# Will this change to a Trainium2 kernel pass its check?

The kernel runs 3 model parts in a row (ast, sdxl, stablelm) on the 8 cores of one Trainium2 chip. It is written with Tile and Bass and kept as a source tree under src/, which a build step joins into one file. The check builds it, runs it in the instruction-level simulator with the race detector on, and compares the outputs with a reference. The source before the change passes.

## The change

~~~diff
--- a/src/ast/attention.py
+++ b/src/ast/attention.py
@@ -3,10 +3,12 @@
 from src.common.mlp import Norm, share
 from src.common.qkv import GROUPS, Split, kqv
 from src.common.residual import project
-def qkv(k, p, i, x, pieces, filler):
+def qkv(k, p, i, x, pieces, filler, after_share=None):
     cols = p.cols
-    norm = Norm(CHUNKS, EPS, lambda c: cols.get(("g_a", i), c), lambda c: cols.get(("b_a", i), c), on_act=2, groups=GROUPS)
-    share(k, p, norm, x, pieces, filler, buffer=p.hTq)
+    g, b = (lambda c, key=key: p.early.get((key, i), c) for key in ("g_a", "b_a"))
+    share(k, p, Norm(CHUNKS, EPS, g, b, on_act=2, groups=GROUPS), x, pieces, filler, buffer=p.hTq)
+    if after_share:
+        after_share()
     k.warm(5, k.arena.banks[5])
     for tally, mark in p.h_ready:
         tally.wait(k.nc.tensor, mark)
@@ -17,7 +19,7 @@
     k.loaded(f"b_o{i}", nc.vector)
     m = k.dve.tick(nc.vector.tensor_tensor(p.xb[:, :WIDTH], p.x[:, :WIDTH], p.wide_of("b_o", i), op=ALU.add))
     tally, mark = p.got["mix"]
-    k.stream.window((60, 61)[i], (tally, mark))
+    k.stream.window((40, 38)[i], (tally, mark))
     tally.wait(nc.tensor, mark)
     return project(k, p, f"ast{i}_o", p.mix_in, CHUNKS, PIECES, k.arena.banks[0:2], m)
 
--- a/src/ast/layer.py
+++ b/src/ast/layer.py
@@ -5,27 +5,35 @@
 from src.common.consts import clear_qk, zero_row
 from src.common.dims import CORES, OWN
 from src.sdxl import memory
-def run(k, p, warm, constants, sdxl):
+def run(k, p, warm, more_loads, stages, sdxl):
     nc = k.nc
-    clear_qk(k, p.Q, p.K, p.V)
     loaded = k.loaded("x", nc.vector)
     pieces = [(0, 384, *loaded), (384, WIDTH, *loaded)]
-    k.warm(14, k.arena.banks[5])
-    p.cols.turn(k.arena.banks[0])
+    k.warm(8, k.arena.banks[5])
+    p.early.turn(k.arena.banks[0])
+    def first_steps():
+        p.cols.turn(k.arena.banks[6])
+        clear_qk(k, p.Q, p.K, p.V)
+        p.x_mark = k.dve.tick(nc.vector.tensor_copy(p.x[:, :WIDTH], p.x_in[:]))
     for i in range(LAYERS):
         x = p.x_in if i == 0 else p.x
         p.ones = zero_row(k, p.Q) if i else 0
-        qkv(k, p, i, x, pieces, warm)
         if i == 0:
-            p.x_mark = k.dve.tick(nc.vector.tensor_copy(p.x[:, :WIDTH], p.x_in[:]))
+            qkv(k, p, i, x, pieces, warm, first_steps)
+        else:
+            qkv(k, p, i, x, pieces, lambda: (memory.turn(k, sdxl), k.warm(5, k.arena.banks[5])))
         v_bias = lambda u, i=i: p.cols.by_layer("b_v", i, u // 2)
-        attend(k, p, HEADS, window=(31, 31)[i], before=constants if i == 1 else None, v_bias=v_bias)
+        attend(k, p, HEADS, window=(31, 31)[i], v_bias=v_bias)
         if i == 0:
-            p.more_loads()
+            more_loads()
         pieces = out(k, p, i)
         if i == 1:
             sdxl.load_wide(k, ("b_o",))
-        pieces = mlp(k, p, i, pieces, i == LAYERS - 1, warm, (lambda: memory.send(k, sdxl)) if i == 1 else None)
+        if i == 0:
+            pieces = mlp(k, p, i, pieces, False, warm)
+        else:
+            between = {4 * (n + 1): stage for n, stage in enumerate(stages)}
+            pieces = mlp(k, p, i, pieces, True, lambda: memory.keys_values(k, sdxl), lambda: memory.send(k, sdxl), between)
     return pieces
 def gather(k, p, y0_all):
     k.dve.wait(k.nc.gpsimd, p.x_mark)
--- a/src/ast/mlp.py
+++ b/src/ast/mlp.py
@@ -1,7 +1,7 @@
 from src.ast.config import CHUNKS, EPS, OWN_BLOCKS, PIECES
 from src.common.dims import ALU, OWN
 from src.common.mlp import Mlp, Norm, biased, hidden, share
-def mlp(k, p, i, pieces, last, filler, after_share=None):
+def mlp(k, p, i, pieces, last, filler, after_share=None, between={}):
     cols = p.cols
     norm = Norm(CHUNKS, EPS, lambda c: cols.get(("g_m", i), c), lambda c: cols.get(("b_m", i), c), on_act=2, groups=(((0,), None), ((1,), "pair")))
     c = Mlp(
@@ -19,7 +19,7 @@
     if after_share:
         after_share()
     xb_mark = biased(k, p, c)
-    hidden(k, p, c)
+    hidden(k, p, c, between)
     sibling(k, p, i)
     return own(k, p, i, xb_mark, p.y0 if last else p.x)
 def product(k, p, i, group, bank, at, cols, stop):
--- a/src/ast/plan.py
+++ b/src/ast/plan.py
@@ -5,15 +5,19 @@
 from src.common.dims import BF16, DIE, F32, HEAD, OWN, P, UNIT
 from src.common.stream import Entry, Side, rows
 from src.common.tally import Slot
-COLUMN_KEYS = ("g_a", "b_a", "g_m", "b_m", "b_up")
+EARLY_KEYS = ("g_a", "b_a")
+COLUMN_KEYS = ("g_m", "b_m", "b_up")
 WIDE_KEYS = ("b_o", "b_down")
 OWN_HEADS = HEADS.units * HEAD
+def early_columns(k):
+    parts = [(key, k.ins[f"ast_{key}"].rearrange("l n -> (l n)")) for key in EARLY_KEYS]
+    return Columns(k, "ast_early", KEPT + KEPT_PLAN["cols"][0], parts, SHARED + SHARED_PLAN["scratch"][0])
 def columns(k):
     parts = [(key, k.ins[f"ast_{key}"].rearrange("l n -> (l n)")) for key in COLUMN_KEYS]
     b_k, b_q, b_v = (k.ins[f"ast_b_{key}"] for key in "kqv")
     parts.append(("b_kq", [(0, 0, b_k[:, 0:P]), (2, 0, b_k[:, P:]), (2, HEAD, b_q[:, :HEAD]), (4, 0, b_q[:, HEAD:])]))
     parts.append(("b_v", [(0, 0, b_v[:, 0:P]), (2, 0, b_v[:, P:]), (2, HEAD, b_v[:, :HEAD])]))
-    return Columns(k, "ast", KEPT + KEPT_PLAN["cols"][0], parts, SHARED + SHARED_PLAN["scratch"][0])
+    return Columns(k, "ast", KEPT + KEPT_PLAN["cols"][0] + 96, parts, SHARED + SHARED_PLAN["scratch"][0] + 256)
 def weights(k):
     out = []
     for i in range(LAYERS):
@@ -47,7 +51,7 @@
         self.part = a.shared("ast_part", [OWN, WIDTH], BF16)
         self.sums_in = a.shared("ast_sums", [OWN, WIDTH], BF16)
         self.got = {}
-        self.cols = columns(k)
+        self.early, self.cols = early_columns(k), columns(k)
     def wide_of(self, key, layer, cols=WIDTH):
         return self.wide[:, WIDE_KEYS.index(key) * 2 + layer, :cols]
     def load_wide(self, k, i, keys=WIDE_KEYS):
--- a/src/common/arena.py
+++ b/src/common/arena.py
@@ -41,13 +41,13 @@
     mixn0=(27008, 384),
     mixn1=(27392, 384),
     ast_hTq=(49920, 4608),
-    sdxl_hTq=(57600, 7680),
+    sdxl_hTq=(54528, 7680),
     scratch=(30336, 2304),
     KTc=(33280, 2560),
     Vs=(27776, 2560),
     Vc=(35840, 3840),
     mem=(57600, 4096),
-    memT=(61696, 4096),
+    memT=(62208, 4096),
     q2=(7680, 3840),
     PTc=(39680, 3840),
     mix_tok=(27904, 2560),
--- a/src/common/consts.py
+++ b/src/common/consts.py
@@ -1,4 +1,4 @@
-from src.common.dims import ACTF, ALU, BF16, F32, P
+from src.common.dims import ACTF, ALU, BF16, F32, HEAD, P
 def identity(k):
     nc, ident = k.nc, k.ident
     m = k.pool.tick(nc.gpsimd.memset(ident[:], 1.0))
@@ -57,7 +57,7 @@
     nc = k.nc
     k.dve.tick(nc.vector.memset(Q[64:P], 0.0))
     k.dve.tick(nc.vector.memset(K[64:P], 0.0))
-    k.dve.tick(nc.vector.memset(V[:, 0], 1.0))
+    k.dve.tick(nc.vector.memset(V[:, 0, :, :, HEAD:], 1.0))
     k.dve.wait(nc.scalar, k.dve.at)
     k.act.tick(nc.scalar.activation(K[64:65], K[64:65], ACTF.Copy, scale=0.0, bias=1.0))
 def zero_row(k, Q):
--- a/src/common/mlp.py
+++ b/src/common/mlp.py
@@ -33,7 +33,7 @@
 def biased(k, p, c):
     k.loaded(c.wide[0], k.nc.vector)
     return k.dve.tick(k.nc.vector.tensor_tensor(p.xb[:, : c.width], p.x[:, : c.width], c.wide[1], op=ALU.add))
-def hidden(k, p, c):
+def hidden(k, p, c, between={}):
     nc, banks = k.nc, k.arena.banks
     unit = 0
     k.warm(5, banks[5])
@@ -49,6 +49,8 @@
         n = len(slots)
         cols = slice(slots[0] * OWN, (slots[-1] + 1) * OWN)
         for m in range(c.blocks):
+            if unit in between:
+                between[unit]()
             out = p.hid[:, m, cols]
             for i, name in enumerate(names):
                 bank = banks[(len(names) * unit + i) % 6]
--- a/src/schedule.py
+++ b/src/schedule.py
@@ -22,10 +22,11 @@
     a = ast_plan.Plan(k)
     s = sdxl_plan.Plan(k, a)
     q = lm_plan.Plan(k, s)
-    with section(k, "ast"):
+    with section(k, "ast_sdxl", apart=(y0_all,), late=lambda: hand_over(k, y0_all, "y0", ranks=(0,))):
         k.stream.add(stream_order(k, a, s, q))
+        k.stream.window(9)
+        a.early.load(nc.scalar)
         a.cols.load(nc.scalar)
-        k.stream.window(17)
         q.load_table(k)
         k.start_warm()
         identity(k)
@@ -33,23 +34,16 @@
         memory.constants(k, s)
         def warm():
             k.warm(10, k.arena.banks[5])
-        def constants():
-            memory.turn(k, s)
-            s.cols.turn(k.arena.banks[5])
-            lm_plan.constants(k, q, *k.arena.banks[4:6])
-            memory.keys_values(k, s)
         def more_loads():
             s.cols.load(nc.sync)
             q.cols.load(nc.sync)
             q.load_angles(k)
-        a.more_loads = more_loads
-        pieces = ast.run(k, a, warm, constants, s)
-    with section(k, "sdxl_attention", apart=(y0_all,), late=lambda: hand_over(k, y0_all, "y0", ranks=(0,))):
-        pieces = sdxl.attention(k, s, a.y0, pieces, a.x_mark, lambda: ast.gather(k, a, y0_all))
+        stages = [lambda: s.cols.turn(k.arena.banks[6]), *lm_plan.constants(k, q, *k.arena.banks[6:8])]
+        pieces = ast.run(k, a, warm, more_loads, stages, s)
+        sdxl.attention(k, s, a.y0, pieces, a.x_mark, lambda: ast.gather(k, a, y0_all))
     store(tc, outs[0], y0_all)
-    with section(k, "sdxl"):
-        pieces = sdxl.rest(k, s, pieces, lambda: lm.clear(k, q))
-    with section(k, "lm_norm", apart=(y1_all,), late=lambda: hand_over(k, y1_all, "y1", ranks=(0,), eng=nc.sync)):
+    with section(k, "sdxl_lm", apart=(y1_all,), late=lambda: hand_over(k, y1_all, "y1", ranks=(0,), eng=nc.sync)):
+        pieces = sdxl.rest(k, s, a.y0, lambda: lm.clear(k, q))
         lm.norm(k, q, pieces)
         sdxl.gather(k, s, y1_all)
     store(tc, outs[1], y1_all)
--- a/src/sdxl/layer.py
+++ b/src/sdxl/layer.py
@@ -12,11 +12,10 @@
     qkv(k, p, y0, pieces)
     gather()
     attend(k, p, HEADS, window=39, before=lambda: memory.spread_values(k, p), gelu=False)
+def rest(k, p, y0, after_share):
     p.load_wide(k, ("b_co", "b_down"))
     memory.clear_q2(k, p)
-    return out(k, p, y0)
-def rest(k, p, pieces, after_share):
-    return mlp(k, p, cross(k, p, pieces), after_share)
+    return mlp(k, p, cross(k, p, out(k, p, y0)), after_share)
 def gather(k, p, y1_all):
     k.dve.wait(k.nc.gpsimd, p.x_mark)
     k.exchange.send("y1", lambda me, to: [(p.y1[:, :], y1_all[me * OWN : (me + 1) * OWN, :])] if to == 0 else [])
--- a/src/sdxl/plan.py
+++ b/src/sdxl/plan.py
@@ -57,7 +57,7 @@
         return self.wide[:, WIDE_KEYS.index(key), :]
     def columns(self, k):
         parts = [(key, k.ins[f"sdxl_{key}"][:]) for key in COLUMN_KEYS]
-        return Columns(k, "sdxl", KEPT + KEPT_PLAN["cols"][0] + 480, parts, SHARED + SHARED_PLAN["scratch"][0] + 256)
+        return Columns(k, "sdxl", KEPT + KEPT_PLAN["cols"][0] + 480, parts, SHARED + SHARED_PLAN["scratch"][0] + 512)
     def memory_items(self, k):
         return [
             Side("mem", lambda: k.side("mem", self.mem[:], k.ins["sdxl_mem"][:, :]), 4096),
--- a/src/sdxl/self_attention.py
+++ b/src/sdxl/self_attention.py
@@ -29,7 +29,7 @@
     k.dve.tick(nc.vector.tensor_tensor(p.xb[:, :WRAP], y0[:, :], bias[:, :WRAP], op=ALU.add))
     m = k.dve.tick(nc.vector.tensor_tensor(p.xb[:, WRAP:], y0[:, : WIDTH - WRAP], bias[:, WRAP:], op=ALU.add))
     tally, mark = p.got["mix"]
-    k.stream.window(39, (tally, mark))
+    k.stream.window(52, (tally, mark))
     tally.wait(nc.tensor, mark)
     ex.sent("y0").wait(nc.vector, ex.sent("y0").at)
     return project(k, p, "sdxl_o", p.mix_in, CHUNKS, PIECES, k.arena.banks[0:4], m)
--- a/src/stablelm/plan.py
+++ b/src/stablelm/plan.py
@@ -44,12 +44,12 @@
         self.y = a.shared("lm_y", [P, 3, OWN_COLS], BF16)
         self.nmb, self.recs = a.kept("nmb", [P, 4, 4], BF16, tag="lm_nmb"), sdxl.maxima[2]
         self.rows = [k.nc.dram_tensor(f"y2_{t}", [n, WIDTH], BF16) for t, (_, n) in enumerate(BLOCKS)]
-        scratch = SHARED + SHARED_PLAN["scratch"][0] + 768
+        scratch = SHARED + SHARED_PLAN["scratch"][0] + 1024
         self.angles = a.put("lm_angles", [P, 2, 3, ROTARY], BF16, scratch)
         self.anglesT = a.put("lm_anglesT", [32, 2, POSITIONS], BF16, scratch + 192)
     def columns(self, k):
         parts = [(key, k.ins[f"stablelm_{key}"][:]) for key in COLUMN_KEYS]
-        return Columns(k, "lm", KEPT + KEPT_PLAN["cols"][0] + 832, parts, SHARED + SHARED_PLAN["scratch"][0] + 512)
+        return Columns(k, "lm", KEPT + KEPT_PLAN["cols"][0] + 832, parts, SHARED + SHARED_PLAN["scratch"][0] + 768)
     def load_angles(self, k):
         queue = k.nc.sync
         for i, key in enumerate(("cos", "sin")):
@@ -62,38 +62,37 @@
         k.loads["lm_table"].tick(k.nc.gpsimd.dma_start(out=self.tables[:], in_=table[:]), 16)
 def constants(k, p, bank_a, bank_b):
     nc, pool = k.nc, nc_pool(k)
-    p.cols.turn(bank_a)
-    first = p.cols.first["b_a"]
-    p.shift_mark = k.dve.tick(nc.vector.tensor_copy(p.shift[:], p.cols.cols[:, first : first + CHUNKS]))
-    k.loaded("lm_angles", nc.tensor)
-    k.loaded("lm_table", nc.tensor)
-    for i in range(2):
-        bank = bank_b
-        bank.claim(nc.tensor)
-        out = bank.ap.bitcast(BF16)
+    def columns():
+        p.cols.turn(bank_b)
+        first = p.cols.first["b_a"]
+        p.shift_mark = k.dve.tick(nc.vector.tensor_copy(p.shift[:], p.cols.cols[:, first : first + CHUNKS]))
+        k.dve.wait(nc.vector, k.dve.tick(nc.vector.memset(p.anglesT[:], 1.0)))
+        pool(lambda: nc.gpsimd.memset(p.masks[:], 0.0))
+        for i, sign in ((0, 1), (1, -1)):
+            pool(
+                lambda: nc.gpsimd.affine_select(
+                    out=p.masks[:, i], in_=p.masks[:, i], pattern=[[-sign, P]], compare_op=ALU.is_ge, fill=NEVER, base=0, channel_multiplier=sign
+                )
+            )
+    def turn(i):
+        k.loaded("lm_angles", nc.tensor)
+        bank_a.claim(nc.tensor)
+        out = bank_a.ap.bitcast(BF16)
         for c in range(3):
             n = min(P, POSITIONS - c * P)
             ins = nc.tensor.transpose(out[:ROTARY, c * P : c * P + n], p.angles[:n, i, c, :], k.ident[:n, :n])
         k.pe.wait(nc.vector, k.pe.tick(ins))
-        if i == 0:
-            m = k.dve.tick(nc.vector.memset(p.anglesT[:], 1.0))
-            k.dve.wait(nc.vector, m)
-        m = k.dve.tick(nc.vector.tensor_copy(p.anglesT[:ROTARY, i, :], out[:ROTARY, :POSITIONS]))
-        bank.give(k.dve)
-        k.dve.wait(nc.tensor, m)
-        bank = bank_a
-        bank.claim(nc.tensor)
-        ins = nc.tensor.matmul(bank.ap[:, :POSITIONS], lhsT=p.tables[:32, P:], rhs=p.anglesT[:, i, :], start=True, stop=True)
+        p.turned_mark = k.dve.tick(nc.vector.tensor_copy(p.anglesT[:ROTARY, i, :], out[:ROTARY, :POSITIONS]))
+        bank_a.give(k.dve)
+    def spread(i):
+        k.loaded("lm_table", nc.tensor)
+        k.dve.wait(nc.tensor, p.turned_mark)
+        bank_b.claim(nc.tensor)
+        ins = nc.tensor.matmul(bank_b.ap[:, :POSITIONS], lhsT=p.tables[:32, P:], rhs=p.anglesT[:, i, :], start=True, stop=True)
         k.pe.wait(nc.vector, k.pe.tick(ins))
-        k.dve.tick(nc.vector.tensor_copy((p.cos, p.sin)[i][:, :POSITIONS], bank.ap[:, :POSITIONS]))
-        bank.give(k.dve)
-    pool(lambda: nc.gpsimd.memset(p.masks[:], 0.0))
-    for i, sign in ((0, 1), (1, -1)):
-        pool(
-            lambda: nc.gpsimd.affine_select(
-                out=p.masks[:, i], in_=p.masks[:, i], pattern=[[-sign, P]], compare_op=ALU.is_ge, fill=NEVER, base=0, channel_multiplier=sign
-            )
-        )
+        k.dve.tick(nc.vector.tensor_copy((p.cos, p.sin)[i][:, :POSITIONS], bank_b.ap[:, :POSITIONS]))
+        bank_b.give(k.dve)
+    return [columns, lambda: turn(0), lambda: (spread(0), turn(1)), lambda: spread(1)]
 def nc_pool(k):
     def run(emit):
         k.pool.wait(k.nc.gpsimd, k.pool.at)
~~~

## Review

The diff narrows the V memset in clear_qk to the columns from HEAD on and moves clear_qk behind share, into first_steps. This read of src/common/consts.py asks which engines write Q, K and V there, and which waits follow those writes.

~~~text
$ cat -n src/common/consts.py | sed -n '1,80p'
1	from src.common.dims import ACTF, ALU, BF16, F32, P
2	def identity(k):
3	    nc, ident = k.nc, k.ident
4	    m = k.pool.tick(nc.gpsimd.memset(ident[:], 1.0))
5	    k.pool.wait(nc.gpsimd, m)
6	    k.pool.tick(
7	        nc.gpsimd.affine_select(
8	            out=ident[:], in_=ident[:], pattern=[[1, P]], compare_op=ALU.is_equal, fill=0.0, base=0, channel_multiplier=-1
9	        )
10	    )
11	    k.ident_mark = k.pool.at
12	class Columns:
13	    def __init__(self, k, name, offset, parts, rows_at):
14	        self.k, self.name, self.parts, self.first = k, f"{name}_cols", parts, {}
15	        total, self.layer_cols = 0, {}
16	        for key, src in parts:
17	            n = max(row + s.shape[0] for row, _, s in src) if isinstance(src, list) else src.shape[-1] // P
18	            self.first[key] = total
19	            self.layer_cols[key] = n // 2
20	            total += n
21	        assert total <= P
22	        self.total = total
23	        self.rows = k.arena.put(f"{name}_rows", [P, P], BF16, rows_at)
24	        self.cols = k.arena.put(f"{name}_cols", [P, total], F32, offset)
25	    def load(self, queue, keys=None):
26	        for key, src in self.parts:
27	            at = self.first[key]
28	            if keys is not None and key not in keys:
29	                continue
30	            if isinstance(src, list):
31	                for row, col, s in src:
32	                    n, m = s.shape
33	                    self.k.side(self.name, self.rows[at + row : at + row + n, col : col + m], s, queue)
34	            else:
35	                n = src.shape[-1] // P
36	                self.k.side(self.name, self.rows[at : at + n, :], src.rearrange("(n p) -> n p", p=P), queue)
37	    def turn(self, bank):
38	        k, nc = self.k, self.k.nc
39	        k.loaded(self.name, nc.tensor)
40	        k.pool.wait(nc.tensor, k.ident_mark)
41	        bank.claim(nc.tensor)
42	        out = bank.ap.bitcast(BF16)[:, : self.total]
43	        m = k.pe.tick(nc.tensor.transpose(out, self.rows[: self.total, :], k.ident[: self.total, : self.total]))
44	        k.pe.wait(nc.vector, m)
45	        m = k.dve.tick(nc.vector.tensor_copy(self.cols[:], out))
46	        bank.give(k.dve)
47	        for eng in (nc.vector, nc.scalar):
48	            k.dve.wait(eng, m)
49	    def by_layer(self, key, layer, n):
50	        at = self.first[key] + 2 * n + layer
51	        return self.cols[:, at : at + 1]
52	    def get(self, key, start=0, n=1):
53	        key, layer = key if key not in self.first else (key, 0)
54	        at = self.first[key] + layer * self.layer_cols[key] + start
55	        return self.cols[:, at : at + n]
56	def clear_qk(k, Q, K, V):
57	    nc = k.nc
58	    k.dve.tick(nc.vector.memset(Q[64:P], 0.0))
59	    k.dve.tick(nc.vector.memset(K[64:P], 0.0))
60	    k.dve.tick(nc.vector.memset(V[:, 0], 1.0))
61	    k.dve.wait(nc.scalar, k.dve.at)
62	    k.act.tick(nc.scalar.activation(K[64:65], K[64:65], ACTF.Copy, scale=0.0, bias=1.0))
63	def zero_row(k, Q):
64	    nc = k.nc
65	    k.pe.wait(nc.gpsimd, k.pe.at)
66	    k.pool.wait(nc.gpsimd, k.pool.at)
67	    return k.pool.tick(nc.gpsimd.memset(Q[64:65], 0.0))
~~~

Lines 56-62 show DVE clearing Q and K from partition 64 and V[:, 0], then ACT writing K[64:65] after a DVE wait; lines 37-48 show turn making vector and scalar wait. The diff hunk of src/ast/attention.py imports kqv and Split from src/common/qkv.py. Which engines read and write Q, K and V there, and behind which waits?

~~~text
$ cat -n src/common/qkv.py | sed -n '1,80p'
1	from src.common.dims import ACTF, ALU, DIE, HEAD, OWN, P, UNIT
2	from src.common.heads import QUARTER, by_chunk, far_plan
3	GROUPS = (((0,), None), ((1,), "pair_a"), ((2, 3), "die_a"))
4	class Split:
5	    def __init__(self, layer, heads, chunks, bias=None):
6	        self.layer, self.heads, self.chunks, self.bias, units = layer, heads, chunks, bias, heads.units
7	        self.contents = [("k", u) for u in range(units)] + [("q", u) for u in range(units)]
8	        self.k_blocks = (units + 1) // 2
9	def kqv(k, p, s):
10	    units, ex, banks, pool = s.heads.units, k.exchange, k.arena.banks, k.nc.gpsimd
11	    kq_banks, v_banks = banks[:units], banks[units : min(8, units + DIE)]
12	    for slots, got in GROUPS:
13	        if got:
14	            tally, mark = p.got[got]
15	            tally.wait(k.nc.tensor, mark)
16	        last = slots is GROUPS[-1][0]
17	        marks = [block(k, p, s, b, slots, kq_banks[b]) for b in range(s.k_blocks)]
18	        if last:
19	            for b, mark in enumerate(marks):
20	                evacuate(k, p, s, b, kq_banks[b], mark)
21	            if "past" in p.got:
22	                tally, mark = p.got["past"]
23	                tally.wait(pool, mark)
24	            send(k, p, "k", far_plan(units, K=p.K))
25	        for slot in slots:
26	            values(k, p, s, slot, v_banks[slot % len(v_banks)])
27	        if last:
28	            k.stream.release(f"{s.layer}_v")
29	            send(k, p, "v", far_plan(units, V=p.V))
30	        for b in range(s.k_blocks, units):
31	            mark = block(k, p, s, b, slots, kq_banks[b])
32	            if last:
33	                evacuate(k, p, s, b, kq_banks[b], mark)
34	    k.stream.release(f"{s.layer}_kq")
35	    p.h_pair_read = (k.pe, k.pe.at)
36	def send(k, p, name, plan):
37	    for tally in (k.dve, k.act):
38	        tally.wait(k.nc.gpsimd, tally.at)
39	    k.exchange.send(name, plan, distances=(DIE,))
40	    p.got[name] = k.exchange.got(name, 1)
41	def block(k, p, s, b, slots, bank):
42	    w = k.stream.use(f"{s.layer}_kq")
43	    a, z = slots[0], slots[-1] + 1
44	    if a == 0:
45	        bank.claim(k.nc.tensor)
46	    out = by_chunk(bank.ap[:, :UNIT], a, z - a)
47	    for c in range(s.chunks):
48	        h = p.hTq[:, a:z, c, :].rearrange("p s (c t) -> p s c t", t=QUARTER)
49	        ins = k.nc.tensor.matmul(out, lhsT=w[:, c, b * P : (b + 1) * P], rhs=h, start=c == 0, stop=c == s.chunks - 1)
50	    return k.pe.tick(ins)
51	def evacuate(k, p, s, b, bank, mark):
52	    nc = k.nc
53	    for side, (eng, tally) in enumerate(((nc.vector, k.dve), (nc.scalar, k.act))):
54	        name, u = s.contents[2 * b + side]
55	        rows = slice(side * HEAD, (side + 1) * HEAD)
56	        sent = k.exchange.sent("k")
57	        if name == "k":
58	            sent.wait(eng, sent.at)
59	        k.pe.wait(eng, mark)
60	        dst = p.K[0:HEAD, 0, u, :] if name == "k" else p.Q[0:HEAD, u * UNIT : (u + 1) * UNIT]
61	        src, bias = bank.ap[rows, :UNIT], s.bias(b)[rows] if s.bias else None
62	        if eng is nc.vector:
63	            tally.tick(nc.vector.tensor_copy(dst, src) if bias is None else nc.vector.tensor_scalar(dst, src, bias, None, ALU.add))
64	        else:
65	            tally.tick(nc.scalar.copy(dst, src) if bias is None else nc.scalar.activation(dst, src, ACTF.Identity, bias=bias))
66	        bank.give(tally)
67	def values(k, p, s, slot, bank):
68	    nc, units = k.nc, s.heads.units
69	    w = k.stream.use(f"{s.layer}_v")
70	    bank.claim(nc.tensor)
71	    cols = units * HEAD
72	    for c in range(s.chunks):
73	        ins = nc.tensor.matmul(bank.ap[:OWN, :cols], lhsT=p.hTq[:, slot, c, :], rhs=w[:, c, :], start=c == 0, stop=c == s.chunks - 1)
74	    mark = k.pe.tick(ins)
75	    to, engines = slice(QUARTER * slot, QUARTER * (slot + 1)), ((nc.vector, k.dve), (nc.scalar, k.act))
76	    for chunk in range(3):
77	        eng, tally = engines[(slot + chunk) % 2]
78	        sent = k.exchange.sent("v")
79	        sent.wait(eng, sent.at)
80	        k.pe.wait(eng, mark)
~~~

Lines 60-66 show DVE and ACT evacuating into K[0:HEAD] and Q[0:HEAD], and lines 75-80 the chunk loop of values with its waits; lines 36-40 show the send waiting on both tallies. The copies of values into V are cut off at line 80. Which V entries do they write?

~~~text
$ cat -n src/common/qkv.py | sed -n '75,110p'
75	    to, engines = slice(QUARTER * slot, QUARTER * (slot + 1)), ((nc.vector, k.dve), (nc.scalar, k.act))
76	    for chunk in range(3):
77	        eng, tally = engines[(slot + chunk) % 2]
78	        sent = k.exchange.sent("v")
79	        sent.wait(eng, sent.at)
80	        k.pe.wait(eng, mark)
81	        rows = slice(QUARTER * chunk, QUARTER * (chunk + 1))
82	        dst, src = p.V[to, 0, 0:units, chunk, 0:HEAD], bank.ap[rows, :cols].rearrange("p (u e) -> p u e", u=units)
83	        tally.tick(nc.vector.tensor_copy(dst, src) if eng is nc.vector else nc.scalar.copy(dst, src))
84	    for _, tally in engines:
85	        bank.give(tally)
~~~

The diff moves sdxl_hTq to 54528 and memT to 62208 in src/common/arena.py and shifts row buffers inside scratch at 30336. This read asks which other shared and kept tiles lie at those offsets.

~~~text
$ cat -n src/common/arena.py | sed -n '1,80p'
1	from src.common.dims import BANK, BF16, F32, P
2	from src.common.tally import Slot
3	RING = 91 * 1024
4	KEPT = RING
5	KEPT_PLAN = dict(
6	    ident=(0, 256),
7	    cols=(256, 1024),
8	    wide=(1280, 9216),
9	    x=(10496, 5120),
10	    xb=(15616, 5120),
11	    xn=(20736, 2560),
12	    hT=(23296, 1920),
13	    mix_in=(25216, 1920),
14	    stats=(27136, 192),
15	    small=(27328, 64),
16	    nm2=(27392, 64),
17	    nmb=(27456, 64),
18	    recs=(27520, 64),
19	    onehot=(27584, 1024),
20	    nmc=(28608, 64),
21	    nmcT=(28672, 1152),
22	    kvc=(29824, 832),
23	    lm_tables=(30656, 512),
24	    lm_cos=(31168, 672),
25	    lm_sin=(31840, 672),
26	    lm_masks=(32512, 512),
27	    idle=(33024, 1024),
28	    lm_shift=(34048, 32),
29	    lm_bias=(34080, 32),
30	    token=(34112, 64),
31	)
32	KEPT_BYTES = 34176
33	SHARED = KEPT + KEPT_BYTES
34	SHARED_PLAN = dict(
35	    Q=(0, 3840),
36	    K=(3840, 7680),
37	    V=(11520, 3968),
38	    PT0=(15488, 4608),
39	    PT1=(20096, 4608),
40	    mixT=(24704, 2304),
41	    mixn0=(27008, 384),
42	    mixn1=(27392, 384),
43	    ast_hTq=(49920, 4608),
44	    sdxl_hTq=(57600, 7680),
45	    scratch=(30336, 2304),
46	    KTc=(33280, 2560),
47	    Vs=(27776, 2560),
48	    Vc=(35840, 3840),
49	    mem=(57600, 4096),
50	    memT=(61696, 4096),
51	    q2=(7680, 3840),
52	    PTc=(39680, 3840),
53	    mix_tok=(27904, 2560),
54	    hT_all=(49920, 7680),
55	    sdxl_part=(21760, 7680),
56	    ast_hT=(39680, 2304),
57	    ast_hid=(41984, 4608),
58	    ast_part=(46592, 1536),
59	    ast_sums=(48128, 1536),
60	    sums_in=(39680, 10240),
61	    hid=(57600, 7680),
62	    act0=(65280, 768),
63	    act1=(66048, 768),
64	    lm_hT=(0, 7680),
65	    lm_xres=(12288, 1536),
66	    lm_mix_all=(13824, 10240),
67	    lm_q=(24064, 1344),
68	    lm_k=(25408, 1344),
69	    lm_t0=(26752, 1344),
70	    lm_t1=(28096, 1344),
71	    lm_spun0=(29440, 1344),
72	    lm_spun1=(30784, 1344),
73	    lm_Q=(32128, 2688),
74	    lm_K=(34816, 2688),
75	    lm_PT0=(37504, 1920),
76	    lm_PT1=(39424, 1920),
77	    lm_V=(41344, 1600),
78	    lm_mix=(42944, 1536),
79	    lm_mixT=(44480, 1280),
80	    lm_vT=(45760, 1344),
~~~

qkv.py lines 75-83 write V[to, 0, 0:units, chunk, 0:HEAD] on DVE and ACT, and the arena now puts sdxl_hTq (54528, 7680) over part of hT_all (49920, 7680) and mem (57600, 4096). Which lines allocate hTq, hT_all, mem, memT, K, V and the other large shared tiles, or use hT_all, memT or far_plan?

~~~text
$ grep -rnE '\.shared\(|\.kept\(|\.put\(|far_plan|hT_all|memT\b' src
src/sdxl/plan.py:29:        self.x = a.kept("x", [OWN, WIDTH], F32, tag="sdxl_x")
src/sdxl/plan.py:30:        self.xb = a.kept("xb", [OWN, WIDTH], F32, tag="sdxl_xb")
src/sdxl/plan.py:31:        self.y1 = a.kept("x", [OWN, WIDTH], BF16, tag="sdxl_y1")
src/sdxl/plan.py:32:        self.wide = a.kept("wide", [OWN, len(WIDE_KEYS), WIDTH], BF16, tag="sdxl_wide")
src/sdxl/plan.py:33:        self.hTq, self.h_pair_read = a.shared("sdxl_hTq", [P, DIE, CHUNKS, OWN], BF16), None
src/sdxl/plan.py:36:        self.mixT = a.shared("mixT", [P, 3 * UNIT], BF16, tag="sdxl_mixT")
src/sdxl/plan.py:37:        self.mem = a.shared("mem", [MEM, MEM_CHUNKS * P], BF16)
src/sdxl/plan.py:38:        self.memT = a.shared("memT", [P, MEM_CHUNKS, MEM], BF16)
src/sdxl/plan.py:39:        self.k_own = a.kept("kvc", [P, 2, MEM], BF16, tag="k_own")
src/sdxl/plan.py:40:        self.v_own = a.put("v_own", [MEM, OWN_KV], BF16, KEPT + KEPT_PLAN["kvc"][0] + 512)
src/sdxl/plan.py:41:        self.KTc = a.shared("KTc", [P, CHUNKS, MEM], BF16)
src/sdxl/plan.py:42:        self.Vs = a.shared("Vs", [MEM, WIDTH], BF16)
src/sdxl/plan.py:43:        self.Vc = a.shared("Vc", [MEM, 2 * CHUNKS, HEAD + 2], BF16)
src/sdxl/plan.py:44:        self.onehot = a.kept("onehot", [P, 4, P], BF16)
src/sdxl/plan.py:45:        self.q2 = a.shared("q2", [P, CHUNKS, 2, OWN], BF16)
src/sdxl/plan.py:46:        self.nmc = a.kept("nmc", [OWN, 2 * CHUNKS], BF16)
src/sdxl/plan.py:47:        self.nmcT = a.kept("nmcT", [P, 3, 2 * OWN], BF16)
src/sdxl/plan.py:48:        self.PTc = a.shared("PTc", [P, 2 * CHUNKS, OWN], BF16)
src/sdxl/plan.py:49:        self.mix_tok = a.shared("mix_tok", [OWN, 2 * CHUNKS, HEAD], BF16)
src/sdxl/plan.py:50:        self.rec = a.kept("stats", [OWN, 2 * CHUNKS], F32, tag="sdxl_rec")
src/sdxl/plan.py:51:        self.hT_all = a.shared("hT_all", [P, 4, CHUNKS, OWN], BF16)
src/sdxl/plan.py:52:        self.acts = [Slot(a.shared(f"act{i}", [P, UNIT], BF16)[:]) for i in range(2)]
src/sdxl/plan.py:53:        self.hid = a.shared("hid", [P, OWN_BLOCKS, 4 * OWN], BF16)
src/sdxl/plan.py:54:        self.part = a.shared("sdxl_part", [P, 3, WIDTH], BF16)
src/sdxl/plan.py:55:        self.sums_in = a.shared("sums_in", [OWN, 4, WIDTH], BF16)
src/sdxl/memory.py:28:        dst = p.memT[:, 8 * h : 8 * h + 8, :]
src/sdxl/memory.py:43:                bank.ap[:rows, col : col + MEM], lhsT=w[:, c, col : col + rows], rhs=p.memT[:, c, :], start=c == 0, stop=c == MEM_CHUNKS - 1
src/sdxl/memory.py:56:        ins = nc.tensor.matmul(bank.ap[:, :OWN_KV], lhsT=p.memT[:, c, :], rhs=w[:, c, :], start=c == 0, stop=c == MEM_CHUNKS - 1)
src/common/norm.py:5:        self.stats = a.kept("stats", [OWN, 8, 6], F32)
src/common/norm.py:6:        self.small = a.kept("small", [OWN, 8], F32)
src/common/norm.py:7:        self.xn = a.kept("xn", [OWN, 1280], BF16)
src/common/norm.py:8:        self.hT = a.kept("hT", [P, 10, OWN], BF16)
src/common/arena.py:50:    memT=(61696, 4096),
src/common/arena.py:54:    hT_all=(49920, 7680),
src/common/arena.py:93:        self.ring = self.put("ring", [P, RING // 2], BF16, 0)
src/common/arena.py:111:        return self.put(name, shape, dtype, offset)
src/common/core.py:15:        self.ident = self.arena.kept("ident", [P, P], BF16)
src/common/core.py:16:        self.idle = self.arena.kept("idle", [P, 512], BF16)
src/common/core.py:17:        self.token = self.arena.kept("token", [32, 4], BF16)
src/common/mlp.py:15:    buffer = p.hT_all if buffer is None else buffer
(89 lines in all)
~~~

The list ended at 40 of 89 lines and did not show K, V or far_plan; it gives memT uses in src/sdxl/memory.py and hT_all as the default buffer in src/common/mlp.py. qkv.py line 2 imports far_plan from src/common/heads.py. Does the far send there carry K rows from 64 on, which a late clear could overwrite on the receiver?

~~~text
$ cat -n src/common/heads.py | sed -n '1,80p'
1	from src.common.dims import DIE, HEAD, OWN, P, UNIT
2	V_COLS = HEAD + 2
3	QUARTER = P // DIE
4	class Heads:
5	    def __init__(self, units):
6	        self.units = units
7	    def head(self, rank, unit):
8	        return self.units * (rank % DIE) + unit
9	    def mix_col(self, unit):
10	        return UNIT * (unit // 2)
11	    def mix_rows(self, unit):
12	        return slice(HEAD, P) if unit % 2 else slice(0, HEAD)
13	def by_chunk(ap, first=0, slots=DIE):
14	    return ap.rearrange("p (c s t) -> p s c t", s=DIE, t=QUARTER)[:, first : first + slots]
15	def far_plan(units, K=None, V=None):
16	    def plan(me, to):
17	        if K is not None:
18	            flat = lambda half: K[0:HEAD, half, 0:units, :].rearrange("p u t -> p (u t)")
19	        else:
20	            flat = lambda half: V[:, half, 0:units, :, :].rearrange("p u c e -> p (u c e)")
21	        return [(flat(0), flat(1))]
22	    return plan
23	def mix_plan(h, unit, mixT, mix_in):
24	    def plan(me, to):
25	        head, at = h.head(me, unit), h.mix_col(unit) + OWN * (me ^ to)
26	        rows = slice(head % 2 * HEAD, head % 2 * HEAD + HEAD)
27	        return [(mixT[h.mix_rows(unit), at : at + OWN], mix_in[rows, head // 2, :])]
28	    return plan
29	def token_runs(rank, first=0, count=OWN, at=None):
30	    start = OWN * rank + first if at is None else at
31	    out, done = [], 0
32	    while done < count:
33	        chunk, p = divmod(start + done, P)
34	        n = min(count - done, P - p)
35	        out.append((first + done, n, chunk, p))
36	        done += n
37	    return out
~~~

Lines 15-22 answer it: the K send covers rows 0:HEAD, the V send fills half 1 only, so neither lands on what clear_qk writes; attend is not in that file. The diff makes memory.turn and memory.keys_values fillers of share in src/common/mlp.py. How often does share call its filler, and which banks and units does hidden use around the new between stages?

~~~text
$ cat -n src/common/mlp.py | sed -n '1,80p'
1	from src.common.dims import ACTF, ALU, OWN, P
2	from src.common.norm import layer_norm
3	class Norm:
4	    def __init__(self, chunks, eps, gain, shift, on_act, groups, lands_on=(), **layer_norm):
5	        self.chunks, self.eps, self.gain, self.shift, self.on_act = chunks, eps, gain, shift, on_act
6	        self.groups, self.lands_on, self.layer_norm = groups, lands_on, layer_norm
7	class Mlp:
8	    def __init__(self, layer, chunks, blocks, gated, bias, wide, norm, entry, windows):
9	        self.layer, self.chunks, self.blocks, self.gated = layer, chunks, blocks, gated
10	        self.bias, self.wide, self.groups, self.norm, self.entry, self.windows = bias, wide, norm.groups, norm, entry, windows
11	        self.width = chunks * P
12	def share(k, p, c, x, pieces, filler=None, buffer=None, blocks=None):
13	    nc, ex = k.nc, k.exchange
14	    sources = [(x[:, a:z], tally, mark) for a, z, tally, mark in pieces]
15	    buffer = p.hT_all if buffer is None else buffer
16	    out, sent = buffer[:, 0], ex.sent(c.groups[-1][1])
17	    for eng in (nc.vector, nc.scalar):
18	        sent.wait(eng, sent.at)
19	        if p.h_pair_read:
20	            p.h_pair_read[0].wait(eng, p.h_pair_read[1])
21	    p.h_ready = layer_norm(k, x, sources, c.eps, blocks or c.chunks, c.gain, c.shift, k.arena.banks[6:8], c.on_act, out=out, filler=filler, **c.layer_norm)
22	    for tally, mark in p.h_ready:
23	        tally.wait(nc.gpsimd, mark)
24	    if c.lands_on:
25	        ex.drain(*c.lands_on)
26	    src = out.rearrange("p c n -> p (c n)")
27	    names = {s: name for slots, name in c.groups for s in slots if s}
28	    to_slot = lambda me, to: [(src, buffer[:, me ^ to].rearrange("p c n -> p (c n)"))]
29	    ex.send(c.groups[-1][1], to_slot, distances=list(names), ends=lambda d: names[d])
30	    for slots, name in c.groups:
31	        if name:
32	            p.got[name] = ex.got(name, len([s for s in slots if s]))
33	def biased(k, p, c):
34	    k.loaded(c.wide[0], k.nc.vector)
35	    return k.dve.tick(k.nc.vector.tensor_tensor(p.xb[:, : c.width], p.x[:, : c.width], c.wide[1], op=ALU.add))
36	def hidden(k, p, c):
37	    nc, banks = k.nc, k.arena.banks
38	    unit = 0
39	    k.warm(5, banks[5])
40	    names = ("gate", "up") if c.gated else ("up",)
41	    for tally, mark in p.h_ready:
42	        tally.wait(nc.tensor, mark)
43	    for slots, got in c.groups:
44	        if got:
45	            tally, mark = p.got[got]
46	            tally.wait(nc.tensor, mark)
47	        if c.windows.get(got):
48	            k.stream.window(c.windows[got], (tally, mark))
49	        n = len(slots)
50	        cols = slice(slots[0] * OWN, (slots[-1] + 1) * OWN)
51	        for m in range(c.blocks):
52	            out = p.hid[:, m, cols]
53	            for i, name in enumerate(names):
54	                bank = banks[(len(names) * unit + i) % 6]
55	                entry, block, last = c.entry(name, m)
56	                w = k.stream.use(entry)
57	                bank.claim(nc.tensor)
58	                for j in range(c.chunks):
59	                    ins = nc.tensor.matmul(
60	                        bank.ap[:, : n * OWN].rearrange("p (r n) -> p r n", r=n),
61	                        lhsT=w[:, j, block * P : (block + 1) * P],
62	                        rhs=p.hT_all[:, slots[0] : slots[-1] + 1, j, :],
63	                        start=j == 0,
64	                        stop=j == c.chunks - 1,
65	                    )
66	                mark = k.pe.tick(ins)
67	                if last and slots is c.groups[-1][0]:
68	                    k.stream.release(entry, mark)
69	                bias, src = c.bias(name, m), bank.ap[:, : n * OWN]
70	                if i == 0:
71	                    act = p.acts[unit % 2] if c.gated else None
72	                    k.pe.wait(nc.scalar, mark)
73	                    if c.gated:
74	                        act.claim(nc.scalar)
75	                    a = k.act.tick(nc.scalar.activation(act.ap[:, : n * OWN] if c.gated else out, src, ACTF.Gelu_apprx_tanh, bias=bias))
76	                    bank.give(k.act)
77	                else:
78	                    k.pe.wait(nc.vector, mark)
79	                    k.act.wait(nc.vector, a)
80	                    k.dve.tick(nc.vector.scalar_tensor_tensor(out, src, bias, act.ap[:, : n * OWN], ALU.add, ALU.mult))
~~~

share hands filler to layer_norm with banks 6 and 7 (line 21), and hidden rotates banks 0 to 5 (line 54), so those lines did not show how often the filler runs. The diff reorders keys_values but no stream order. Where is a filler called, and where are stream entries, sides and windows declared and used?

~~~text
$ grep -rnE 'filler\(|filler:|stream\.(use|window|add)|Entry\(|Side\(|x_in\b|stream_order|clear_q2|self\.V =|self\.V,|spread_values\(|def (claim|give)' src
src/sdxl/self_attention.py:32:    k.stream.window(39, (tally, mark))
src/sdxl/self_attention.py:35:    return project(k, p, "sdxl_o", p.mix_in, CHUNKS, PIECES, k.arena.banks[0:4], m)
src/sdxl/layer.py:14:    attend(k, p, HEADS, window=39, before=lambda: memory.spread_values(k, p), gelu=False)
src/sdxl/layer.py:16:    memory.clear_q2(k, p)
src/sdxl/mlp.py:35:    k.stream.window(9, (k.pe, k.pe.at))
src/sdxl/mlp.py:46:                w = k.stream.use(f"sdxl_down{m // 5}")
src/sdxl/mlp.py:71:    k.stream.window(9, *got.values())
src/sdxl/plan.py:11:    return [Entry(f"sdxl_{key}{i}", CHUNKS, rows(w, 0, CHUNKS, 640 * i, 640)) for i in range(2)]
src/sdxl/plan.py:13:    return [Entry(f"sdxl_{key}", MEM_CHUNKS, rows(k.ins[f"sdxl_w_{key}"], 0, MEM_CHUNKS)) for key in ("ck", "cv")]
src/sdxl/plan.py:16:    out = [Entry("sdxl_kq", CHUNKS, *k_q_v[:2]), Entry("sdxl_v", CHUNKS, k_q_v[2])]
src/sdxl/plan.py:21:            out.append(Entry(f"sdxl_{key}{i}", CHUNKS, rows(k.ins[f"sdxl_w_{key}"], 0, CHUNKS, 640 * i, 640)))
src/sdxl/plan.py:22:    out += [Entry(f"sdxl_down{i}", 5, rows(k.ins["sdxl_w_down"], 5 * i, 5)) for i in range(2)]
src/sdxl/plan.py:34:        self.Q, self.K, self.V, self.PT, self.mixn, self.mix_in = ast.Q, ast.K, ast.V, ast.PT, ast.mixn, ast.mix_in
src/sdxl/plan.py:63:            Side("mem", lambda: k.side("mem", self.mem[:], k.ins["sdxl_mem"][:, :]), 4096),
src/sdxl/memory.py:11:def clear_q2(k, p):
src/sdxl/memory.py:37:    w = k.stream.use("sdxl_ck")
src/sdxl/memory.py:53:    w = k.stream.use("sdxl_cv")
src/sdxl/memory.py:81:def spread_values(k, p):
src/sdxl/cross_attention.py:18:        w = k.stream.use(f"sdxl_cq{half}")
src/sdxl/cross_attention.py:104:    k.act.tick(nc.scalar.copy(p.mix_in[:, first : first + count, :], src))
src/sdxl/cross_attention.py:111:    k.stream.window(52)
src/sdxl/cross_attention.py:141:    return project(k, p, "sdxl_co", p.mix_in, CHUNKS, PIECES, k.arena.banks[0:4], xb_mark)
src/schedule.py:26:        k.stream.add(stream_order(k, a, s, q))
src/schedule.py:28:        k.stream.window(17)
src/schedule.py:64:def stream_order(k, a, s, q):
src/common/norm.py:43:    if filler:
src/common/norm.py:44:        filler()
src/common/arena.py:13:    mix_in=(25216, 1920),
src/common/mlp.py:48:            k.stream.window(c.windows[got], (tally, mark))
src/common/mlp.py:56:                w = k.stream.use(entry)
src/common/tally.py:21:    def claim(self, eng):
src/common/tally.py:25:    def give(self, tally, mark=None):
src/common/attend.py:6:    k.stream.window(window, p.got["v"])
src/common/attend.py:10:        ex.send("mix", mix_plan(heads, u, p.mixT, p.mix_in), distances=range(DIE))
src/common/attend.py:28:        self.Q, self.K, self.V, self.mixT, self.PT, self.mixn = p.Q, p.K, p.V, p.mixT, p.PT, p.mixn
src/common/qkv.py:42:    w = k.stream.use(f"{s.layer}_kq")
src/common/qkv.py:69:    w = k.stream.use(f"{s.layer}_v")
src/common/heads.py:23:def mix_plan(h, unit, mixT, mix_in):
src/common/heads.py:27:        return [(mixT[h.mix_rows(unit), at : at + OWN], mix_in[rows, head // 2, :])]
src/common/residual.py:6:        w = k.stream.use(f"{layer}{entry}")
(61 lines in all)
~~~

src/common/norm.py lines 43-44 call the filler once, so memory.turn and keys_values run once each there; sdxl_ck and sdxl_cv are used in src/sdxl/memory.py lines 37 and 53. The diff moves those uses and changes four windows. How does src/common/stream.py order loads, uses and releases, and what does a window count bound?

~~~text
$ cat -n src/common/stream.py | sed -n '1,80p'
1	from src.common.arena import RING
2	from src.common.dims import P
3	from src.common.tally import Tally
4	STEP = 3200
5	AHEAD = 4
6	class Entry:
7	    def __init__(self, name, chunks, *sources):
8	        self.name, self.chunks, self.sources, cols = name, chunks, [], 0
9	        for src in sources:
10	            self.sources.append((cols, src.shape[-1], src))
11	            cols += src.shape[-1]
12	        self.cols = cols
13	        self.bytes = 2 * chunks * cols
14	        self.offset = self.ap = None
15	        self.marks = []
16	        self.freed = None
17	class Side:
18	    def __init__(self, name, emit, size):
19	        self.name, self.emit, self.bytes = name, emit, size
20	class Stream:
21	    def __init__(self, k):
22	        self.k, self.nc, self.eng = k, k.nc, k.nc.sync
23	        self.sems = [Tally(k.tc, f"load{i}") for i in range(2 * AHEAD)]
24	        self.queue, self.resident, self.by_name, self.late = [], [], {}, []
25	        self.head = 0
26	        self.steps = []
27	        self.ahead = 3
28	    def add(self, items):
29	        self.queue += items
30	        for e in items:
31	            assert e.name not in self.by_name, e.name
32	            self.by_name[e.name] = e
33	    def use(self, name, eng=None):
34	        e = self.by_name[name]
35	        while e.ap is None:
36	            self.late.append(self.queue[0].name)
37	            assert self._next(), f"{name}: the ring is too small for this order"
38	        for tally, mark in e.marks:
39	            tally.wait(eng or self.nc.tensor, mark)
40	        return e.ap
41	    def release(self, name, mark=None):
42	        self.by_name[name].freed = self.k.pe.at if mark is None else mark
43	    def window(self, kilobytes, *after):
44	        left = 1024 * kilobytes
45	        while self.queue and self.queue[0].bytes <= left:
46	            size = self.queue[0].bytes
47	            for tally, mark in after:
48	                tally.wait(self.eng, mark)
49	            if not self._next():
50	                return
51	            left -= size
52	    def _next(self):
53	        e = self.queue[0]
54	        if isinstance(e, Side):
55	            self.queue.pop(0)
56	            e.emit()
57	            return True
58	        at = self.head if self.head + e.bytes <= RING else 0
59	        over = [r for r in self.resident if r.offset < at + e.bytes and r.offset + r.bytes > at]
60	        if any(r.freed is None for r in over):
61	            return False
62	        self.queue.pop(0)
63	        for r in over:
64	            self.k.pe.wait(self.eng, r.freed)
65	        self.resident = [r for r in self.resident if r not in over] + [e]
66	        e.offset = at
67	        flat = self.k.arena.ring[:, at // 2 : at // 2 + e.bytes // 2]
68	        e.ap = flat.rearrange("p (c m) -> p c m", c=e.chunks)
69	        step = max(1, STEP // (2 * e.cols))
70	        for c in range(0, e.chunks, step):
71	            part = slice(c, min(c + step, e.chunks))
72	            self._step([(e.ap[:, part, at : at + n], src[:, part]) for at, n, src in e.sources])
73	        e.marks = self.steps[-AHEAD:]
74	        self.head = at + e.bytes
75	        return True
76	    def _step(self, moves):
77	        if len(self.steps) >= self.ahead:
78	            tally, mark = self.steps[-self.ahead]
79	            tally.wait(self.eng, mark)
80	        tally = self.sems[len(self.steps) % len(self.sems)]
~~~

Lines 33-40 and 52-61 show that use forces loads in queue order and asserts when an unreleased entry lies in the way, and that a Side is emitted only when the queue reaches it. stream_order stands in src/schedule.py at line 64. Where do the mem Side, sdxl_ck and sdxl_cv stand against the layer 1 entries that memory.turn now precedes?

~~~text
$ cat -n src/schedule.py | sed -n '18,90p'
18	    k = Core(tc, ins, outs)
19	    k.norm = NormBuffers(k)
20	    y0_all = nc.dram_tensor("y0_all", [TOKENS, 768], BF16)
21	    y1_all = nc.dram_tensor("y1_all", [TOKENS, 1280], BF16)
22	    a = ast_plan.Plan(k)
23	    s = sdxl_plan.Plan(k, a)
24	    q = lm_plan.Plan(k, s)
25	    with section(k, "ast"):
26	        k.stream.add(stream_order(k, a, s, q))
27	        a.cols.load(nc.scalar)
28	        k.stream.window(17)
29	        q.load_table(k)
30	        k.start_warm()
31	        identity(k)
32	        k.norm.start(k)
33	        memory.constants(k, s)
34	        def warm():
35	            k.warm(10, k.arena.banks[5])
36	        def constants():
37	            memory.turn(k, s)
38	            s.cols.turn(k.arena.banks[5])
39	            lm_plan.constants(k, q, *k.arena.banks[4:6])
40	            memory.keys_values(k, s)
41	        def more_loads():
42	            s.cols.load(nc.sync)
43	            q.cols.load(nc.sync)
44	            q.load_angles(k)
45	        a.more_loads = more_loads
46	        pieces = ast.run(k, a, warm, constants, s)
47	    with section(k, "sdxl_attention", apart=(y0_all,), late=lambda: hand_over(k, y0_all, "y0", ranks=(0,))):
48	        pieces = sdxl.attention(k, s, a.y0, pieces, a.x_mark, lambda: ast.gather(k, a, y0_all))
49	    store(tc, outs[0], y0_all)
50	    with section(k, "sdxl"):
51	        pieces = sdxl.rest(k, s, pieces, lambda: lm.clear(k, q))
52	    with section(k, "lm_norm", apart=(y1_all,), late=lambda: hand_over(k, y1_all, "y1", ranks=(0,), eng=nc.sync)):
53	        lm.norm(k, q, pieces)
54	        sdxl.gather(k, s, y1_all)
55	    store(tc, outs[1], y1_all)
56	    with section(k, "lm", apart=q.rows):
57	        lm.rest(k, q)
58	        for t in range(3):
59	            hand_over(k, q.rows[t], f"lm_y{t}", ranks=(0,))
60	        k.exchange.drain()
61	    for (first, n), rows in zip(BLOCKS, q.rows):
62	        store(tc, outs[2][first : first + n, :], rows)
63	    print("loads outside the windows:", k.stream.late)
64	def stream_order(k, a, s, q):
65	    return a.items(k, s.memory_items(k)) + sdxl_plan.weights(k) + lm_plan.weights(k)
66	def store(tc, out, src):
67	    for arm in tc.SwitchCoreId([mybir.EngineType.SP]):
68	        if rank_of(arm) == 0:
69	            tc.nc.sync.dma_start(out=out[:, :], in_=src[: out.shape[0], :])
~~~

Line 65 shows the queue is a.items, given memory_items, then the sdxl and lm weights, so the place of mem inside the ast entries is not shown yet. The src/ast/plan.py hunk holds weights and Plan. Is mem emitted before layer 1, where does x_in lie, and which shape has V?

~~~text
$ cat -n src/ast/plan.py | sed -n '17,90p'
17	def weights(k):
18	    out = []
19	    for i in range(LAYERS):
20	        of = lambda key: k.ins[f"ast_w_{key}"][i]
21	        out.append(Entry(f"ast{i}_kq", CHUNKS, rows(of("k"), 0, CHUNKS), rows(of("q"), 0, CHUNKS)))
22	        out += [Entry(f"ast{i}_{key}", CHUNKS, rows(of(key), 0, CHUNKS)) for key in ("v", "o")]
23	        out += [Entry(f"ast{i}_up{j}", CHUNKS, rows(of("up"), 0, CHUNKS, WIDTH * j, WIDTH)) for j in range(2)]
24	        out += [Entry(f"ast{i}_down{j}", CHUNKS, rows(of("down"), CHUNKS * j, CHUNKS)) for j in range(2)]
25	    return out
26	class Plan:
27	    def __init__(self, k):
28	        a = k.arena
29	        self.x_in = a.put("x_in", [OWN, WIDTH], BF16, SHARED + SHARED_PLAN["PT1"][0])
30	        self.x = a.kept("x", [OWN, WIDTH], F32, tag="ast_x")
31	        self.xb = a.kept("xb", [OWN, WIDTH], F32, tag="ast_xb")
32	        self.y0 = a.put("ast_y0", [OWN, WIDTH], BF16, KEPT + KEPT_PLAN["x"][0] + 3072)
33	        self.wide = a.kept("wide", [OWN, 2 * len(WIDE_KEYS), WIDTH], BF16, tag="ast_wide")
34	        self.hTq = a.shared("ast_hTq", [P, DIE, CHUNKS, OWN], BF16)
35	        self.Q = a.shared("Q", [P, 5 * UNIT], BF16)
36	        self.K = a.shared("K", [P, 2, 5, UNIT], BF16)
37	        self.V = a.shared("V", [P, 2, 5, 3, V_COLS], BF16)
38	        self.mixT = a.shared("mixT", [P, 2 * UNIT], BF16, tag="ast_mixT")
39	        self.mix_in = a.kept("mix_in", [P, 10, OWN], BF16)
40	        self.maxima = (a.kept("nm2", [P, 2, 3, 2], F32), a.kept("nmb", [P, 2, 4], BF16), a.kept("recs", [P, 2, 4], F32))
41	        self.mixn = [Slot(a.shared(f"mixn{i}", [P, 3, HEAD], BF16)[:]) for i in range(2)]
42	        self.PT = [Slot(a.shared(f"PT{i}", [P, 6, UNIT], BF16)[:]) for i in range(2)]
43	        self.hT_all = a.shared("ast_hT", [P, 2, CHUNKS, OWN], BF16)
44	        self.h_pair_read = None
45	        self.hid = a.shared("ast_hid", [P, OWN_BLOCKS, 2 * OWN], BF16)
46	        self.acts = None
47	        self.part = a.shared("ast_part", [OWN, WIDTH], BF16)
48	        self.sums_in = a.shared("ast_sums", [OWN, WIDTH], BF16)
49	        self.got = {}
50	        self.cols = columns(k)
51	    def wide_of(self, key, layer, cols=WIDTH):
52	        return self.wide[:, WIDE_KEYS.index(key) * 2 + layer, :cols]
53	    def load_wide(self, k, i, keys=WIDE_KEYS):
54	        for key in keys:
55	            src = k.ins[f"ast_{key}"][i, :]
56	            k.side(f"{key}{i}", self.wide_of(key, i, src.shape[0]), src.partition_broadcast(OWN))
57	    def items(self, k, memory):
58	        first = [Side("x", lambda: k.side("x", self.x_in[:], k.ins["ast_x"][:, :]), 1536)]
59	        w = weights(k)
60	        wide = [Side(f"ast_wide{i}{key}", lambda i=i, key=key: self.load_wide(k, i, (key,)), 1536) for i in range(LAYERS) for key in WIDE_KEYS]
61	        return first + w[0:3] + wide[0:2] + w[3:9] + memory + w[9:10] + wide[2:4] + w[10:]
~~~

Line 61 places memory_items after layer 0's weights and layer 1's kq and v; line 29 puts x_in in PT1, and line 37 shows V as 2 by 5 by 3 by V_COLS. The earlier list names src/sdxl/memory.py. Which banks and waits join turn, keys_values and send now that they are split, and when are sdxl_ck and sdxl_cv released?

~~~text
$ cat -n src/sdxl/memory.py | sed -n '1,80p'
1	from src.common.dims import BF16, HEAD, P
2	from src.sdxl.config import MEM, MEM_CHUNKS, OWN_KV
3	def constants(k, p):
4	    nc = k.nc
5	    def pool(emit):
6	        k.pool.wait(nc.gpsimd, k.pool.at)
7	        k.pool.tick(emit())
8	    pool(lambda: nc.gpsimd.memset(p.Vc[:, :, HEAD], 1.0))
9	    pool(lambda: nc.gpsimd.memset(p.nmcT[:], 0.0))
10	    pool(lambda: nc.gpsimd.tensor_copy(p.onehot[:], k.ident[:, 0:4].unsqueeze(2).to_broadcast([P, 4, P])))
11	def clear_q2(k, p):
12	    nc = k.nc
13	    k.pe.wait(nc.gpsimd, k.pe.at)
14	    for side, rows in ((0, slice(HEAD, P)), (1, slice(0, HEAD))):
15	        k.pool.wait(nc.gpsimd, k.pool.at)
16	        k.pool.tick(nc.gpsimd.memset(p.q2[rows, :, side, :], 0.0))
17	def turn(k, p):
18	    nc, banks = k.nc, k.arena.banks
19	    k.loaded("mem", nc.tensor)
20	    for h in range(2):
21	        bank = banks[4 + h]
22	        bank.claim(nc.tensor)
23	        out = bank.ap.bitcast(BF16)
24	        for j in range(8):
25	            c = 8 * h + j
26	            ins = nc.tensor.transpose(out[:, j * P : (j + 1) * P], p.mem[:, c * P : (c + 1) * P], k.ident[:])
27	        k.pe.wait(nc.scalar, k.pe.tick(ins))
28	        dst = p.memT[:, 8 * h : 8 * h + 8, :]
29	        k.act.tick(nc.scalar.copy(dst, out.rearrange("p (c m) -> p c m", c=8)))
30	        bank.give(k.act)
31	    p.memT_mark = k.act.at
32	def keys_values(k, p):
33	    keys(k, p)
34	    values(k, p)
35	def keys(k, p):
36	    nc, bank = k.nc, k.arena.banks[4]
37	    w = k.stream.use("sdxl_ck")
38	    k.act.wait(nc.tensor, p.memT_mark)
39	    bank.claim(nc.tensor)
40	    for rows, col in ((P, 0), (OWN_KV - P, P)):
41	        for c in range(MEM_CHUNKS):
42	            ins = nc.tensor.matmul(
43	                bank.ap[:rows, col : col + MEM], lhsT=w[:, c, col : col + rows], rhs=p.memT[:, c, :], start=c == 0, stop=c == MEM_CHUNKS - 1
44	            )
45	    m = k.pe.tick(ins)
46	    k.stream.release("sdxl_ck", m)
47	    k.pe.wait(nc.scalar, m)
48	    k.act.tick(nc.scalar.copy(p.k_own[:, 0, :], bank.ap[:, :MEM]))
49	    k.act.tick(nc.scalar.copy(p.k_own[: OWN_KV - P, 1, :], bank.ap[: OWN_KV - P, MEM : 2 * MEM]))
50	    bank.give(k.act)
51	def values(k, p):
52	    nc, bank = k.nc, k.arena.banks[5]
53	    w = k.stream.use("sdxl_cv")
54	    bank.claim(nc.tensor)
55	    for c in range(MEM_CHUNKS):
56	        ins = nc.tensor.matmul(bank.ap[:, :OWN_KV], lhsT=p.memT[:, c, :], rhs=w[:, c, :], start=c == 0, stop=c == MEM_CHUNKS - 1)
57	    m = k.pe.tick(ins)
58	    k.stream.release("sdxl_cv", m)
59	    k.pe.wait(nc.scalar, m)
60	    k.act.tick(nc.scalar.copy(p.v_own[:], bank.ap[:, :OWN_KV]))
61	    bank.give(k.act)
62	    p.v_own_mark = k.act.at
63	def send(k, p):
64	    k.act.wait(k.nc.gpsimd, p.v_own_mark)
65	    k.exchange.send("memory", lambda me, to: key_moves(p, me) + value_moves(p, me))
66	    p.got["memory"] = k.exchange.got("memory", 8)
67	def cuts(start, count, *steps):
68	    edges = {0, count}
69	    for origin, step in steps:
70	        edges |= {e for e in range(1, count) if (start + e - origin) % step == 0}
71	    edges = sorted(edges)
72	    return [(a, b - a) for a, b in zip(edges, edges[1:])]
73	def key_moves(p, me):
74	    out, first = [], OWN_KV * me
75	    for s, n in cuts(first, OWN_KV, (0, P), (first, P)):
76	        g = first + s
77	        out.append((p.k_own[s % P : s % P + n, s // P, :], p.KTc[g % P : g % P + n, g // P, :]))
78	    return out
79	def value_moves(p, me):
80	    return [(p.v_own[:], p.Vs[:, OWN_KV * me : OWN_KV * (me + 1)])]
~~~

turn claims banks 4 and 5, ACT gives them back (lines 21-30), keys waits on memT_mark (38), and keys and values release sdxl_ck and sdxl_cv by PE marks (46, 58). Not shown: bodies of warm, attend, section and tally wait, so bank 5 around warm and the merged sections stay open. Does the changed kernel pass?

## Verdict

1. clear_qk runs after share and fills V only from HEAD on. values (qkv.py 75-83) writes 0:HEAD, so those bytes are disjoint; ACT awaits DVE before K[64:65] (consts.py 61). far_plan (heads.py 15-22) lands in K rows 0:HEAD and V half 1, outside what the clear races with. The PE waits in attend were not read: open, likely sound.
2. mem follows layer 1's kq and v (ast/plan.py 61). memory.turn awaits it (memory.py 19); keys awaits memT_mark (38). The split loses no wait.
3. The ring: keys and values release sdxl_ck and sdxl_cv (46, 58). use forces a load in queue order (stream.py 35-37). An unreleased entry in the way would fail the build; likely none is.
4. Bytes: sdxl_hTq ends at 54528 + 7680 = 62208, where memT starts. It still covers mem, and now hT_all from 54528; peers' writes are likely ordered by the mix exchanges. That order is open.
5. hidden rotates banks 0 to 5 (mlp.py 54), the stages use 6 and 7 with claim and give. The filler runs once (norm.py 43-44). OWN_BLOCKS was not read; too few units would skip a stage.
6. Heaviest: warm on bank 5 after turn while ACT copies, if warm does not claim. This is open, likely guarded. Merged sections are open too. The likely outcome is a pass.

Forecast: passes.

## The check

~~~text
tile_stack_ast_sdxl_stablelm.py: 38 modules, 2154 lines
Relative error of output 0 in the simulator: 3.940e-03
Relative error of output 1 in the simulator: 4.774e-03
Relative error of output 2 in the simulator: 4.948e-03
1 passed
~~~

## What the pass rests on

The run passed, with relative errors near 4e-3 to 5e-3, which settles the outcome but not the reason. The narrowed V memset now sits between share and values, with line 61 of consts.py making ACT wait and no wait for DVE itself. How do wait, claim and give in src/common/tally.py treat an engine waiting on its own tally?

~~~text
$ cat -n src/common/tally.py | sed -n '1,40p'
1	class Tally:
2	    def __init__(self, tc, name):
3	        self.sem = tc.alloc_semaphore(name)
4	        self.at = 0
5	        self.seen = {}
6	    def tick(self, ins, by=1):
7	        ins.then_inc(self.sem, by)
8	        self.at += by
9	        return self.at
10	    def expect(self, by):
11	        self.at += by
12	        return self.at
13	    def wait(self, eng, mark):
14	        if mark > self.seen.get(eng.engine, 0):
15	            eng.wait_ge(self.sem, mark)
16	            self.seen[eng.engine] = mark
17	class Slot:
18	    def __init__(self, ap):
19	        self.ap = ap
20	        self.credits = []
21	    def claim(self, eng):
22	        for tally, mark in self.credits:
23	            tally.wait(eng, mark)
24	        self.credits = []
25	    def give(self, tally, mark=None):
26	        self.credits.append((tally, tally.at if mark is None else mark))
~~~

Separately from the body of wait, the question is whether two overlapping writes on one engine count as ordered by program order alone. Which lines of docs/ speak of accesses of the same engine in the race detector?

~~~text
$ grep -rnE '[Ss]ame.engine|[Rr]ace|program order|in.order' docs
(library or docs, not printed)
~~~

tally.py lines 13-16 emit a wait only for a mark the engine has not yet seen, and an engine may wait on its own tally. Does lib/concourse state how the race detector orders two overlapping writes of one engine?

~~~text
$ grep -rnE 'RaceCondition|race.detect|pipelin(ed|ing).*(write|race)|same engine.*(write|race|order|wait)' lib/concourse
(library or docs, not printed)
~~~

The list pointed to lib/concourse/race_detector.pyi, with RaceCondition at line 41 and a rule on descriptors near line 141, but it stated no rule for one engine. Do lines 60 to 139 of that stub say whether instructions of the same engine are ordered without a semaphore?

~~~text
$ cat -n lib/concourse/race_detector.pyi | sed -n '60,139p'
(library or docs, not printed)
~~~

Those lines of the stub did not state a rule for one engine. The source itself hints at one: turn makes vector wait on its own mark (consts.py 47-48). Which other lines of src/ make an engine wait on its own tally, and before what kind of access?

~~~text
$ grep -rnE 'dve\.wait\((nc|k\.nc)\.vector|act\.wait\((nc|k\.nc)\.scalar|pool\.wait\((nc|k\.nc)\.gpsimd|def evac|dve\.wait\(eng' src
src/sdxl/self_attention.py:28:    k.dve.wait(nc.vector, p.x_mark)
src/sdxl/mlp.py:85:                k.dve.wait(nc.vector, xb_mark)
src/sdxl/memory.py:6:        k.pool.wait(nc.gpsimd, k.pool.at)
src/sdxl/memory.py:15:        k.pool.wait(nc.gpsimd, k.pool.at)
src/sdxl/cross_attention.py:88:        k.dve.wait(nc.vector, k.dve.tick(nc.vector.reciprocal(rec, src[:, :, HEAD])))
src/common/norm.py:27:    k.pool.wait(nc.gpsimd, k.pool.at)
src/common/consts.py:5:    k.pool.wait(nc.gpsimd, m)
src/common/consts.py:48:            k.dve.wait(eng, m)
src/common/consts.py:66:    k.pool.wait(nc.gpsimd, k.pool.at)
src/common/attend.py:77:            k.dve.wait(nc.vector, k.dve.at)
src/common/attend.py:139:        k.dve.wait(nc.vector, k.dve.tick(nc.vector.reciprocal(rec, sums[:, :, HEAD])))
src/common/qkv.py:51:def evacuate(k, p, s, b, bank, mark):
src/common/residual.py:16:    k.dve.wait(k.nc.vector, xb_mark)
src/ast/mlp.py:57:        k.dve.wait(nc.vector, xb_mark)
src/ast/attention.py:18:    k.dve.wait(nc.vector, p.x_mark)
src/stablelm/plan.py:69:        k.dve.wait(nc.vector, k.dve.tick(nc.vector.memset(p.anglesT[:], 1.0)))
src/stablelm/plan.py:98:        k.pool.wait(k.nc.gpsimd, k.pool.at)
src/stablelm/attention.py:61:        k.dve.wait(nc.vector, k.dve.tick(nc.vector.reciprocal(rec, src[:rows, blocks, HEAD])))
src/stablelm/weights.py:28:        k.dve.wait(nc.vector, k.dve.at)
src/stablelm/heads.py:38:def evacuate(k, p, name, b, out, bank):
src/stablelm/heads.py:55:    k.dve.wait(nc.vector, k.dve.tick(nc.vector.tensor_tensor(s, spun.ap[:, :POSITIONS], p.sin[:, :POSITIONS], op=ALU.mult)))
~~~

The list shows DVE waiting on its own tally ahead of dependent accesses (norm by Pool too), such as src/stablelm/plan.py line 69, and no such wait in src/common/qkv.py between clear_qk and values. The narrowed memset is thus the choice to test. Does filling all of V[:, 0] at the late place raise a race?

clear_qk now runs after share and ahead of kqv, with the copy of x_in into x, warm and the h_ready waits between. Restricted to the columns from HEAD on, the memset of V keeps off the bytes that values writes. Widened to V[:, 0], it overlaps the DVE copies of values into V[to, 0, 0:units, chunk, 0:HEAD]. ACT waits for DVE at line 61, but DVE waits only for a PE mark and the v send, and on the lines read PE has no wait for the clear. The source makes engines wait on their own tallies, so program order likely does not suffice and a data race on V should be reported.

~~~diff
--- a/src/common/consts.py
+++ b/src/common/consts.py
@@ -57,7 +57,7 @@
     nc = k.nc
     k.dve.tick(nc.vector.memset(Q[64:P], 0.0))
     k.dve.tick(nc.vector.memset(K[64:P], 0.0))
-    k.dve.tick(nc.vector.memset(V[:, 0, :, :, HEAD:], 1.0))
+    k.dve.tick(nc.vector.memset(V[:, 0], 1.0))
     k.dve.wait(nc.scalar, k.dve.at)
     k.act.tick(nc.scalar.activation(K[64:65], K[64:65], ACTF.Copy, scale=0.0, bias=1.0))
 def zero_row(k, Q):
~~~

A data race is likely: the race detector should raise RaceCondition on tile V, between the DVE memset in clear_qk and a DVE copy in values of src/common/qkv.py, layer 0.

~~~text
tile_stack_ast_sdxl_stablelm.py: 38 modules, 2154 lines
E   concourse.bass_interp.WorkerRaceCondition: Worker process crashed during simulation: 1 (exit code 1), 2 (exit code 1), 3 (exit code 1), 4 (exit code 1), 5 (exit code 1), 6 (exit code 1), 7 (exit code 1), 8 (exit code 1)
E   Worker 1 raised bass_rust.RaceCondition: Single-core race (core 0)
E   WRITE(timed_kernel/V_110) without proper synchronization with prior op WRITE(timed_kernel/V_110) which is DVE instruction #16, but this WRITE is only synchronized with DVE instructions through #13.
E   Prior Instruction I-637 : DVE Memset out=[dt.bfloat16@timed_kernel/V_110_set:[[1980, 128], [1, 990]]] mode=Const constant=16256  update:S[dve_done]++1 layer=timed_kernel
E   Current Instruction I-669 : DVE TensorCopy wait:S[pe_done]>=7 out=[dt.bfloat16@timed_kernel/V_110_set:[[1980, 32], [198, 3], [1, 64]]] in=[dt.float32@psum_set+1536:[[4096, 32], [1, 192]]]  update:S[dve_done]++1 layer=timed_kernel
E   Prior WRITE AP: PhysicalAccessPattern(ap=[[1980, 128], [1, 990]], offset=0, dtype=dt.bfloat16, dynamic_ap_info=None, memref='timed_kernel/V_110', memsetref='timed_kernel/V_110_set', shape_register=None, bass_ap=None)
E   Current WRITE AP: PhysicalAccessPattern(ap=[[1980, 32], [198, 3], [1, 64]], offset=0, dtype=dt.bfloat16, dynamic_ap_info=None, memref='timed_kernel/V_110', memsetref='timed_kernel/V_110_set', shape_register=None, bass_ap=None)
E   Shadow view of prior WRITE:118
E   Shadow view of current WRITE:121
E   Prior Instruction Traceback:
E     File "test_sim_stack_ast_sdxl_stablelm.py", line 1161, in test_tile_stack_ast_sdxl_stablelm
E       _rtest()
E     File "test_sim_stack_ast_sdxl_stablelm.py", line 867, in test_tile_stack_ast_sdxl_stablelm
E       _ret = tile_stack_ast_sdxl_stablelm_kernel(tc, ins, outs)
E     File "src/main.py:35, in tile_stack_ast_sdxl_stablelm_kernel
E       schedule__run(tc, ins, outs)
E     File "src/schedule.py:42, in schedule__run
E       pieces = ast_layer__run(k, a, warm, more_loads, stages, s)
E     File "src/ast/layer.py:22, in ast_layer__run
E       ast_attention__qkv(k, p, i, x, pieces, warm, first_steps)
E     File "src/ast/attention.py:11, in ast_attention__qkv
E       after_share()
E     File "src/ast/layer.py:16, in first_steps
E       common_consts__clear_qk(k, p.Q, p.K, p.V)
E     File "src/common/consts.py:60, in common_consts__clear_qk
E       k.dve.tick(nc.vector.memset(V[:, 0], 1.0))
E   Current Instruction Traceback:
E     File "test_sim_stack_ast_sdxl_stablelm.py", line 1161, in test_tile_stack_ast_sdxl_stablelm
E       _rtest()
E     File "test_sim_stack_ast_sdxl_stablelm.py", line 867, in test_tile_stack_ast_sdxl_stablelm
E       _ret = tile_stack_ast_sdxl_stablelm_kernel(tc, ins, outs)
E     File "src/main.py:35, in tile_stack_ast_sdxl_stablelm_kernel
E       schedule__run(tc, ins, outs)
E     File "src/schedule.py:42, in schedule__run
E       pieces = ast_layer__run(k, a, warm, more_loads, stages, s)
E     File "src/ast/layer.py:22, in ast_layer__run
E       ast_attention__qkv(k, p, i, x, pieces, warm, first_steps)
E     File "src/ast/attention.py:15, in ast_attention__qkv
E       common_qkv__kqv(k, p, common_qkv__Split(f"ast{i}", ast_config__HEADS, ast_config__CHUNKS, bias=lambda b: cols.by_layer("b_kq", i, b)))
E     File "src/common/qkv.py:26, in common_qkv__kqv
...
E     File "src/common/qkv.py:83, in common_qkv__values
E       tally.tick(nc.vector.tensor_copy(dst, src) if eng is nc.vector else nc.scalar.copy(dst, src))
E   caused by RuntimeError: in instruction I-669: OpDebugInfo(OpDebugInfoData { op_name: None, tensorizer_id: None, filename: Some("tile_stack_ast_sdxl_stablelm.py"), lineno: Some(790), bass_funcname: Some("common_qkv__values"), kernel_name: Some("test_tile_stack_ast_sdxl_stablelm:timed_kernel"), 
E   (The other workers' errors are in this exception's `raised`, and on stderr.)
1 failed
~~~

## Why

The changed kernel passed. In src/common/consts.py, clear_qk now fills tile V only in columns HEAD on of half 0, while values in src/common/qkv.py writes columns 0:HEAD there. The try that widened the memset to V[:, 0] at its new place, after share, raised RaceCondition: the memset was DVE instruction #16, and the DVE copy, waiting for pe_done>=7, was synchronized only through #13. These two runs isolate the narrowed memset; they do not isolate the moved arena offsets, windows or merged sections.

In these versions, the DVE copies of values into V held where the earlier DVE memset left their bytes alone, or where turn's wait of vector on a later dve mark stood between them, as before the change; they failed where the two overlapped with no wait reaching the memset.

Read before the verdict: src/common/consts.py:1-80, src/common/qkv.py:1-80, src/common/qkv.py:75-110, src/common/arena.py:1-80, src/common/heads.py:1-80, src/common/mlp.py:1-80, src/common/stream.py:1-80, src/schedule.py:18-90, src/ast/plan.py:17-90, src/sdxl/memory.py:1-80.
